# Will this change to a Trainium2 kernel pass its check?

The kernel runs 3 model parts in a row (fnetb, mingru, cerebras) on the 8 cores of one Trainium2 chip. It is written with Tile and Bass and kept as a source tree under src/, which a build step joins into one file. The check builds it, runs it in the instruction-level simulator with the race detector on, and compares the outputs with a reference. The source before the change passes.

## The change

~~~diff
--- a/src/common/banks.py
+++ b/src/common/banks.py
@@ -5,7 +5,7 @@
 COLUMNS = 0
 FLIP = (3, 2)
 MLP, FNETB_OUT, MLP_OUT = (0, 1, 2, 3), (6, 7), (4, 5)
-GATES, GATES_EARLY = (0, 1, 2, 3, 4, 5), (6, 7)
+GATES, GATES_EARLY = (0, 1, 2, 3, 4), (6, 7)
 OUT, OUT_FLIP = (4, 5), (2, 3)
 KEYS = (6, 7, 2, 3)
 CHAIN = (0, 1, 2, 3)
--- a/src/common/consts.py
+++ b/src/common/consts.py
@@ -38,7 +38,13 @@
             nc.vector.memset(table[:], 0.0)
         at = 0
         for name, n, length in columns:
-            nc.scalar.dma_start(out=self.coltab[at : at + n, 0:length], in_=ins[name].rearrange("(n f) -> n f", n=n))
+            if isinstance(n, tuple):
+                spans, n = n, len(n)
+                for i, (first, count) in enumerate(spans):
+                    spot = self.coltab[at + i : at + i + 1, 0:count]
+                    nc.scalar.dma_start(out=spot, in_=ins[name][first : first + count].unsqueeze(0))
+            else:
+                nc.scalar.dma_start(out=self.coltab[at : at + n, 0:length], in_=ins[name].rearrange("(n f) -> n f", n=n))
             self.where[name] = (at, n, length)
             at += n
         assert at <= 128
--- a/src/mingru/config.py
+++ b/src/mingru/config.py
@@ -1,10 +1,11 @@
 from src.common.layer import EIGHT
 D, CH, FF, EPS = 768, 192, 2048, 1e-6
-KD, KF, P, NB = D // 128, FF // 128, 96, 2
+KD, KF = D // 128, FF // 128
+BLOCKS = ((128, 64), (0, 128))
 CHUNKS = 2
 PER = KF // CHUNKS
 SHARDS = {"mingru_w_y": (None, EIGHT), "mingru_w_u": (None, EIGHT), "mingru_w_f": (None, EIGHT), "mingru_b_u": (EIGHT,), "mingru_b_f": (EIGHT,)}
-COLUMNS = [("mingru_b_u", 2, 96), ("mingru_b_f", 2, 96), ("mingru_g_m", 6, 128)]
+COLUMNS = [("mingru_b_u", BLOCKS, 128), ("mingru_b_f", BLOCKS, 128), ("mingru_g_m", 6, 128)]
 LANES = [("mingru_g_a", 6)]
 ROW_PARTS = [[("mingru_b_o", 0, D)]]
 
--- a/src/mingru/flow.py
+++ b/src/mingru/flow.py
@@ -2,9 +2,8 @@
 from src.common.norm import ACT
 from src.common.rows import EARLY
 from src.mingru import gates, mlp
-from src.mingru.config import NB
 def scan(env):
-    gates.bias(env)
+    gates.prepare(env)
     gates.gates(env)
     norm.table(env, ACT.Sqrt)
 def rest(env, between):
--- a/src/mingru/gates.py
+++ b/src/mingru/gates.py
@@ -2,26 +2,31 @@
 from src.common import banks, exchange, pe
 from src.common.pipeline import Pipeline
 from src.common.rows import blocks, places
-from src.mingru.config import KD, NB, P
+from src.mingru.config import BLOCKS, KD
 ALU = mybir.AluOpType
 ACT = mybir.ActivationFunctionType
-def bias(env):
-    env.nc.vector.tensor_scalar(env.arena["m.bf"][:], env.consts.col("mingru_b_f"), 1.5, 0.5, ALU.add, ALU.mult)
-    env.nc.vector.tensor_scalar(env.arena["m.bu"][:], env.consts.col("mingru_b_u"), -1.0, None, ALU.mult)
+def prepare(env):
+    a, nc = env.arena, env.nc
+    nc.vector.tensor_scalar(a["m.bf"][:], env.consts.col("mingru_b_f"), 1.5, 0.5, ALU.add, ALU.mult)
+    nc.vector.tensor_scalar(a["m.bu"][:], env.consts.col("mingru_b_u"), -1.0, None, ALU.mult)
+    first, n = BLOCKS[0]
+    for i, w in enumerate("fy"):
+        nc.vector.tensor_copy(a["m.wfy"][:, :, i, :], a[f"m.w{w}"][:, :, first : first + n])
 class Columns:
     def __init__(self, env, p, i, b, n, shape, before):
         a, slot = env.arena, i % 2
         self.env, self.p, self.i, self.b, self.n, self.shape = env, p, i, b, n, shape
         self.last, self.same = [*before, None, None][:2]
-        self.keep, self.side, self.trail = (a[f"m.{t}{slot}"][:, b, 0:n] for t in ("keep", "side", "trail"))
-        self.feed = a["m.feed"][:, b, 0:n]
+        self.p_ = slice(0, BLOCKS[b][1])
+        self.keep, self.side, self.trail = (a[f"m.{t}{slot}"][self.p_, b, 0:n] for t in ("keep", "side", "trail"))
+        self.feed = a["m.feed"][self.p_, b, 0:n]
     def run(self, who, ins, *marks):
         self.p.wait(who, *marks)
         return self.p.step(who, ins())
     def keep_gate(self, f, product):
-        act, half, b = self.env.nc.scalar.activation, self.env.consts.number[0.5][0:P], self.b
+        act, half, b = self.env.nc.scalar.activation, self.env.consts.number[0.5][self.p_], self.b
         gone = self.same and self.same.scanned
-        bias = self.env.arena["m.bf"][:, b : b + 1]
+        bias = self.env.arena["m.bf"][self.p_, b : b + 1]
         self.f_read = self.run("act", lambda: act(self.keep, f, ACT.Tanh, bias=bias, scale=0.5), product, gone)
         self.kept = self.run("act", lambda: act(self.keep, self.keep, ACT.Identity, bias=half, scale=0.5), self.f_read)
     def side_gate(self, y, product):
@@ -31,48 +36,57 @@
         v, a, b = self.env.nc.vector, self.env.arena, self.b
         feed = lambda: v.scalar_tensor_tensor(self.feed, self.keep, 1.0, u, ALU.subtract, ALU.mult)
         self.u_read = self.run("dve", feed, product, self.kept, self.last and self.last.scanned)
-        first = self.last.trail[:, self.last.n - 1 : self.last.n] if self.last else a["m.bu"][:, b : b + 1]
+        first = self.last.trail[:, self.last.n - 1 : self.last.n] if self.last else a["m.bu"][self.p_, b : b + 1]
         run = lambda: v.tensor_tensor_scan(self.trail, self.keep, self.feed, first, ALU.mult, ALU.subtract)
         self.scanned = self.run("dve", run, self.u_read, self.same and self.same.zed)
-        z, shape, bias = places(a[f"m.z{b}"])[self.i], self.shape, self.env.consts.col("mingru_b_u", b)
+        z, shape, bias = places(a[f"m.z{b}"])[self.i], self.shape, self.env.consts.col("mingru_b_u", b)[self.p_]
         both = lambda: v.scalar_tensor_tensor(z, shape(self.trail), bias, shape(self.side), ALU.add, ALU.mult)
         self.zed = self.run("dve", both, self.scanned, self.y_read)
-NAMES = ("hT", "wy", "wf", "wu", "bf", "bu", "feed", *(f"{t}{i}" for t in ("keep", "side", "trail") for i in range(2)))
-GROUPS = [(b, w) for b in range(NB) for w in ("wf", "wu", "wy")]
-NARROW = {("wf", 0): (0, 0), ("wy", 0): (0, 1), ("wf", 1): (0, 2), ("wy", 1): (0, 3), ("wu", 0): (1, 0), ("wu", 1): (1, 1)}
+NAMES = ("hT", "wy", "wf", "wu", "wfy", "bf", "bu", "feed", *(f"{t}{i}" for t in ("keep", "side", "trail") for i in range(2)))
+GROUPS = [(0, "fy"), (0, "u"), (1, "f"), (1, "u"), (1, "y")]
+NARROW = [(0, 0), (1, 0), (0, 1), (1, 1), (0, 2)]
 def gates(env):
     a = env.arena
-    wide = [a.bank(b, (P, 448)) for b in banks.GATES]
-    narrow = [a.bank(b, (P, 4, 128)) for b in banks.GATES_EARLY]
+    wide = [a.bank(b, (128, 448)) for b in banks.GATES]
+    narrow = [a.bank(b, (128, 4, 128)) for b in banks.GATES_EARLY]
     (n0, shape0, rhs0), (n1, shape1, rhs1), (_, _, rhs2) = blocks(a["m.hT"])
     with Pipeline(env, "gates", [*(a[f"m.{n}"] for n in NAMES), a["k.cols"], a["k.numbers"], *wide]) as p:
         def product(out, g, rhs, start=True):
-            b, w = GROUPS[g]
-            pairs = [(a[f"m.{w}"][:, k, b * P : (b + 1) * P], rhs(k)) for k in range(KD)]
-            return p.step("pe", pe.chain(env, out, pairs, start=start, skip_group_check=True))
-        spots = [NARROW[w, b] for b, w in GROUPS]
-        first = [narrow[i][:, j, :] for i, j in spots]
-        second = [bank[:] for bank in wide]
-        early = [product(shape0(first[g]), g, rhs0, start=spots[g][1] == 0) for g in range(6)]
-        marks = [product(shape1(second[g]), g, rhs1) for g in range(6)]
-        last = [max((m for m, s in zip(early, spots) if s[0] == i), key=lambda m: m.count) for i in range(2)]
-        before = consume(env, p, 0, (n0, shape0), first, [last[i] for i, _ in spots], [()] * NB)
+            (b, w), (first, n) = GROUPS[g], BLOCKS[GROUPS[g][0]]
+            both = w == "fy"
+            weights = lambda k: a["m.wfy"][:, k].rearrange("p i c -> p (i c)") if both else a[f"m.w{w}"][:, k, first : first + n]
+            pairs = [(weights(k), rhs(k)) for k in range(KD)]
+            return p.step("pe", pe.chain(env, out(slice(0, 128 if both else n)), pairs, start=start, skip_group_check=True))
+        spot = lambda g: (lambda rows: shape0(narrow[NARROW[g][0]][rows, NARROW[g][1], :]))
+        second = lambda g: (lambda rows: shape1(wide[g][rows, :]))
+        every = range(len(GROUPS))
+        early = [product(spot(g), g, rhs0, start=NARROW[g][1] == 0) for g in every]
+        marks = [product(second(g), g, rhs1) for g in every]
+        last = [[m for m, (i, _) in zip(early, NARROW) if i == bank][-1] for bank in range(2)]
+        taken = [narrow[i][:, j, :] for i, j in NARROW]
+        before = consume(env, p, 0, (n0, shape0), taken, [last[i] for i, _ in NARROW], [()] * len(BLOCKS))
         for bank, mark in zip(narrow, (before[1][0].y_read, before[1][0].u_read)):
             p.release(bank, mark)
-        before = consume(env, p, 1, (n1, shape1), second, marks, before)
+        taken = [bank[:] for bank in wide]
+        before = consume(env, p, 1, (n1, shape1), taken, marks, before)
         marks = []
         for g, (b, w) in enumerate(GROUPS):
-            p.wait("pe", getattr(before[b][0], f"{w[1]}_read"))
-            marks.append(product(shape1(second[g]), g, rhs2))
-        before = consume(env, p, 2, (n1, shape1), second, marks, before)
-        for b in range(NB):
+            p.wait("pe", getattr(before[b][0], f"{w[-1]}_read"))
+            marks.append(product(second(g), g, rhs2))
+        before = consume(env, p, 2, (n1, shape1), taken, marks, before)
+        for b in range(len(BLOCKS)):
             p.transfer((a[f"m.zall{b}"][:], a[f"m.z{b}"][:]), before[b][0].zed, **exchange.SWAP)
 def consume(env, p, i, columns, inputs, products, before):
     now = []
-    for b in range(NB):
-        one, at = Columns(env, p, i, b, *columns, before[b]), {w: g for g, (c, w) in enumerate(GROUPS) if c == b}
-        for w, gate in (("wf", one.keep_gate), ("wy", one.side_gate), ("wu", one.scan)):
-            gate(inputs[at[w]], products[at[w]])
+    for b, (_, n) in enumerate(BLOCKS):
+        one = Columns(env, p, i, b, *columns, before[b])
+        at = {w: (inputs[g], products[g]) for g, (c, w) in enumerate(GROUPS) if c == b}
+        if "fy" in at:
+            both, product = at["fy"]
+            at.update(f=(both[0:n], product), y=(both[n : 2 * n], product))
+        one.keep_gate(at["f"][0][0:n], at["f"][1])
+        one.side_gate(at["y"][0][0:n], at["y"][1])
+        one.scan(at["u"][0][0:n], at["u"][1])
         now.append((one, *before[b]))
     return now
 
--- a/src/mingru/load.py
+++ b/src/mingru/load.py
@@ -1,8 +1,9 @@
-from src.mingru.config import CHUNKS, FF, P, PER
+from src.mingru.config import BLOCKS, CHUNKS, FF, PER
 def gates(env):
     return [[(env.arena[f"m.w{n}"][:], env.ins[f"mingru_w_{n}"].rearrange("(p k) c -> p k c", p=128))] for n in "yfu"]
 def out(env):
-    return [[(env.arena["m.wo"][:], env.ins["mingru_w_o"].rearrange("(c p) d -> p c d", p=P))]]
+    src = env.ins["mingru_w_o"].rearrange("(r c) d -> c r d", r=8)
+    return [[(env.arena[f"m.wo{b}"][:], src[first : first + n])] for b, (first, n) in enumerate(BLOCKS)]
 def mlp(env, c, parts):
     n, loads = FF // CHUNKS, []
     for w in parts:
--- a/src/mingru/mlp.py
+++ b/src/mingru/mlp.py
@@ -2,19 +2,19 @@
 from src.common import norm, pe
 from src.common.pipeline import Banks, Pipeline
 from src.common.rows import HALVES
-from src.mingru.config import CHUNKS, EPS, KD, NB, PER
+from src.mingru.config import BLOCKS, CHUNKS, EPS, KD, PER
 ALU = mybir.AluOpType
 ACT = mybir.ActivationFunctionType
 def project_out(env, banks, flip_banks):
-    a, nc, wo, x2, hn = env.arena, env.nc, *(env.arena[f"m.{n}"] for n in ("wo", "x2", "hn"))
+    a, nc, x2, hn = env.arena, env.nc, env.arena["m.x2"], env.arena["m.hn"]
     out = [a.bank(b, (128, 384)) for b in banks]
     for n, c in enumerate(HALVES):
         env.consts.add_row(out[n][:], "mingru_b_o", skip=n * 384, start=True)
         nc.tensor.matmul(out[n][:], env.consts.ident[:], a["f.y"][:, c], start=False, stop=False)
-    for b in range(NB):
+    for b in range(len(BLOCKS)):
         for n, c in enumerate(HALVES):
-            pairs = [(a[f"m.zall{b}"][:, r, :], wo[:, NB * r + b, c]) for r in range(8)]
-            pe.chain(env, out[n][:], pairs, start=False, stop=b == NB - 1)
+            pairs = [(a[f"m.zall{b}"][:, r, :], a[f"m.wo{b}"][:, r, c]) for r in range(8)]
+            pe.chain(env, out[n][:], pairs, start=False, stop=b == len(BLOCKS) - 1)
     env.warm(3)
     rstd = norm.rms_scale(env, "m.n1", [o[:] for o in out], [hn[:, c] for c in HALVES], EPS)
     for n, (c, on) in enumerate(zip(HALVES, ("dve", "act"))):
--- a/src/mingru/plan.py
+++ b/src/mingru/plan.py
@@ -1,20 +1,21 @@
 from src.common import norm
 from src.common.arena import BF16, F32, Buf
 from src.common.layer import Layer
-from src.mingru.config import CH, CHUNKS, COLUMNS, D, FF, KD, KF, LANES, NB, P, PER, ROW_PARTS, SHARDS
+from src.mingru.config import BLOCKS, CH, CHUNKS, COLUMNS, D, FF, KD, KF, LANES, PER, ROW_PARTS, SHARDS
 BUFS = [
     *[Buf(f"m.w{n}", (128, KD, CH), BF16) for n in "yfu"],
-    Buf("m.wo", (P, 16, D), BF16),
+    Buf("m.wfy", (128, KD, 2, 64), BF16),
+    *[Buf(f"m.wo{b}", (n, 8, D), BF16) for b, (_, n) in enumerate(BLOCKS)],
     *[Buf(f"m.w{n}{c}", (128, KD, FF // CHUNKS), BF16) for n in ("gate", "up") for c in range(CHUNKS)],
     *[Buf(f"m.wdown{c}", (128, PER, D), BF16) for c in range(CHUNKS)],
-    Buf("m.bf", (P, NB), F32),
-    Buf("m.bu", (P, NB), F32),
+    Buf("m.bf", (128, len(BLOCKS)), F32),
+    Buf("m.bu", (128, len(BLOCKS)), F32),
     Buf("m.hT", (128, 8, D), BF16, pinned="ahead"),
-    Buf("m.feed", (P, NB, 448), F32),
-    *[Buf(f"m.{t}{i}", (P, NB, 448), F32) for t in ("keep", "trail") for i in range(2)],
-    *[Buf(f"m.side{i}", (P, NB, 448), BF16) for i in range(2)],
-    *[Buf(f"m.z{b}", (P, 8, 128), BF16) for b in range(NB)],
-    *[Buf(f"m.zall{b}", (P, 8, 128), BF16, pinned="ahead") for b in range(NB)],
+    Buf("m.feed", (128, len(BLOCKS), 448), F32),
+    *[Buf(f"m.{t}{i}", (128, len(BLOCKS), 448), F32) for t in ("keep", "trail") for i in range(2)],
+    *[Buf(f"m.side{i}", (128, len(BLOCKS), 448), BF16) for i in range(2)],
+    *[Buf(f"m.z{b}", (n, 8, 128), BF16) for b, (_, n) in enumerate(BLOCKS)],
+    *[Buf(f"m.zall{b}", (n, 8, 128), BF16, pinned="ahead") for b, (_, n) in enumerate(BLOCKS)],
     Buf("m.x2", (128, D), F32),
     Buf("m.hn", (128, D), BF16),
     Buf("m.h2T", (128, KD, 128), BF16),
~~~

## Review

The diff sets BLOCKS in src/mingru/config.py so that block 0 holds 64 columns and block 1 holds 128, and rewrites src/mingru/gates.py so that block 0's f and y are fused in one product. What does the old file show about waits, operand partitions and the transfers at its end?

~~~text
$ cat -n src/mingru/gates.py | sed -n '1,80p'
1	from concourse import mybir
2	from src.common import banks, exchange, pe
3	from src.common.pipeline import Pipeline
4	from src.common.rows import blocks, places
5	from src.mingru.config import KD, NB, P
6	ALU = mybir.AluOpType
7	ACT = mybir.ActivationFunctionType
8	def bias(env):
9	    env.nc.vector.tensor_scalar(env.arena["m.bf"][:], env.consts.col("mingru_b_f"), 1.5, 0.5, ALU.add, ALU.mult)
10	    env.nc.vector.tensor_scalar(env.arena["m.bu"][:], env.consts.col("mingru_b_u"), -1.0, None, ALU.mult)
11	class Columns:
12	    def __init__(self, env, p, i, b, n, shape, before):
13	        a, slot = env.arena, i % 2
14	        self.env, self.p, self.i, self.b, self.n, self.shape = env, p, i, b, n, shape
15	        self.last, self.same = [*before, None, None][:2]
16	        self.keep, self.side, self.trail = (a[f"m.{t}{slot}"][:, b, 0:n] for t in ("keep", "side", "trail"))
17	        self.feed = a["m.feed"][:, b, 0:n]
18	    def run(self, who, ins, *marks):
19	        self.p.wait(who, *marks)
20	        return self.p.step(who, ins())
21	    def keep_gate(self, f, product):
22	        act, half, b = self.env.nc.scalar.activation, self.env.consts.number[0.5][0:P], self.b
23	        gone = self.same and self.same.scanned
24	        bias = self.env.arena["m.bf"][:, b : b + 1]
25	        self.f_read = self.run("act", lambda: act(self.keep, f, ACT.Tanh, bias=bias, scale=0.5), product, gone)
26	        self.kept = self.run("act", lambda: act(self.keep, self.keep, ACT.Identity, bias=half, scale=0.5), self.f_read)
27	    def side_gate(self, y, product):
28	        gone = self.same and self.same.zed
29	        self.y_read = self.run("act", lambda: self.env.nc.scalar.activation(self.side, y, ACT.Silu), product, gone)
30	    def scan(self, u, product):
31	        v, a, b = self.env.nc.vector, self.env.arena, self.b
32	        feed = lambda: v.scalar_tensor_tensor(self.feed, self.keep, 1.0, u, ALU.subtract, ALU.mult)
33	        self.u_read = self.run("dve", feed, product, self.kept, self.last and self.last.scanned)
34	        first = self.last.trail[:, self.last.n - 1 : self.last.n] if self.last else a["m.bu"][:, b : b + 1]
35	        run = lambda: v.tensor_tensor_scan(self.trail, self.keep, self.feed, first, ALU.mult, ALU.subtract)
36	        self.scanned = self.run("dve", run, self.u_read, self.same and self.same.zed)
37	        z, shape, bias = places(a[f"m.z{b}"])[self.i], self.shape, self.env.consts.col("mingru_b_u", b)
38	        both = lambda: v.scalar_tensor_tensor(z, shape(self.trail), bias, shape(self.side), ALU.add, ALU.mult)
39	        self.zed = self.run("dve", both, self.scanned, self.y_read)
40	NAMES = ("hT", "wy", "wf", "wu", "bf", "bu", "feed", *(f"{t}{i}" for t in ("keep", "side", "trail") for i in range(2)))
41	GROUPS = [(b, w) for b in range(NB) for w in ("wf", "wu", "wy")]
42	NARROW = {("wf", 0): (0, 0), ("wy", 0): (0, 1), ("wf", 1): (0, 2), ("wy", 1): (0, 3), ("wu", 0): (1, 0), ("wu", 1): (1, 1)}
43	def gates(env):
44	    a = env.arena
45	    wide = [a.bank(b, (P, 448)) for b in banks.GATES]
46	    narrow = [a.bank(b, (P, 4, 128)) for b in banks.GATES_EARLY]
47	    (n0, shape0, rhs0), (n1, shape1, rhs1), (_, _, rhs2) = blocks(a["m.hT"])
48	    with Pipeline(env, "gates", [*(a[f"m.{n}"] for n in NAMES), a["k.cols"], a["k.numbers"], *wide]) as p:
49	        def product(out, g, rhs, start=True):
50	            b, w = GROUPS[g]
51	            pairs = [(a[f"m.{w}"][:, k, b * P : (b + 1) * P], rhs(k)) for k in range(KD)]
52	            return p.step("pe", pe.chain(env, out, pairs, start=start, skip_group_check=True))
53	        spots = [NARROW[w, b] for b, w in GROUPS]
54	        first = [narrow[i][:, j, :] for i, j in spots]
55	        second = [bank[:] for bank in wide]
56	        early = [product(shape0(first[g]), g, rhs0, start=spots[g][1] == 0) for g in range(6)]
57	        marks = [product(shape1(second[g]), g, rhs1) for g in range(6)]
58	        last = [max((m for m, s in zip(early, spots) if s[0] == i), key=lambda m: m.count) for i in range(2)]
59	        before = consume(env, p, 0, (n0, shape0), first, [last[i] for i, _ in spots], [()] * NB)
60	        for bank, mark in zip(narrow, (before[1][0].y_read, before[1][0].u_read)):
61	            p.release(bank, mark)
62	        before = consume(env, p, 1, (n1, shape1), second, marks, before)
63	        marks = []
64	        for g, (b, w) in enumerate(GROUPS):
65	            p.wait("pe", getattr(before[b][0], f"{w[1]}_read"))
66	            marks.append(product(shape1(second[g]), g, rhs2))
67	        before = consume(env, p, 2, (n1, shape1), second, marks, before)
68	        for b in range(NB):
69	            p.transfer((a[f"m.zall{b}"][:], a[f"m.z{b}"][:]), before[b][0].zed, **exchange.SWAP)
70	def consume(env, p, i, columns, inputs, products, before):
71	    now = []
72	    for b in range(NB):
73	        one, at = Columns(env, p, i, b, *columns, before[b]), {w: g for g, (c, w) in enumerate(GROUPS) if c == b}
74	        for w, gate in (("wf", one.keep_gate), ("wy", one.side_gate), ("wu", one.scan)):
75	            gate(inputs[at[w]], products[at[w]])
76	        now.append((one, *before[b]))
77	    return now
~~~

The old file shows narrow banks released at block 1's y_read and u_read, and transfers waiting on zed. The diff makes coltab rows of unequal length in src/common/consts.py. Which entries are cleared, and how are they transposed?

~~~text
$ cat -n src/common/consts.py | sed -n '1,80p'
1	from concourse import bass, mybir
2	from concourse.masks import make_identity
3	from src.common.arena import BF16, F32, Buf
4	ALU = mybir.AluOpType
5	def bufs(rows, lanes):
6	    return [
7	        Buf("k.ident", (128, 128), BF16),
8	        Buf("k.half", (128, 64), BF16),
9	        Buf("k.own", (128, 16), BF16),
10	        Buf("k.fold", (128, 16), BF16),
11	        Buf("k.numbers", (128, 4), F32),
12	        Buf("k.spare", (1, 1), F32),
13	        Buf("k.mark", (1, 1), BF16),
14	        Buf("k.lane", (128, 4), F32),
15	        Buf("k.coltab", (128, 128), BF16),
16	        *[Buf(f"k.lanes{i}", (128, lanes), dtype) for i, dtype in enumerate((BF16, F32))],
17	        Buf("k.cols", (128, 128), F32),
18	        *[Buf(f"k.rows{i}", (n, 768), BF16) for i, n in enumerate(rows)],
19	        *[Buf(f"k.pick{i}", (n, n, 128), BF16) for i, n in enumerate(rows)],
20	    ]
21	class Consts:
22	    def __init__(self, env, columns, lanes, rows):
23	        self.env, arena = env, env.arena
24	        self.ident, self.half, self.own, self.fold = (arena[f"k.{n}"] for n in ("ident", "half", "own", "fold"))
25	        self.coltab, self.cols = arena["k.coltab"], arena["k.cols"]
26	        self.rows, self.pick = ([arena[f"k.{n}{i}"] for i in range(len(rows))] for n in ("rows", "pick"))
27	        self.number = {x: arena["k.numbers"][:, i : i + 1] for i, x in enumerate((0.5, 0.25, 1e-6, 1e-5))}
28	        self.lane = arena["k.lane"]
29	        self.where, self.row_of = {}, {}
30	        make_identity(env.nc, self.ident[:])
31	        self.lanes = [arena[f"k.lanes{i}"] for i in range(2)]
32	        self.load(columns, lanes, rows)
33	        self.matrices()
34	    def load(self, columns, lanes, rows):
35	        nc, ins = self.env.nc, self.env.ins
36	        nc.vector.memset(self.coltab[:], 0.0)
37	        for table in self.rows:
38	            nc.vector.memset(table[:], 0.0)
39	        at = 0
40	        for name, n, length in columns:
41	            nc.scalar.dma_start(out=self.coltab[at : at + n, 0:length], in_=ins[name].rearrange("(n f) -> n f", n=n))
42	            self.where[name] = (at, n, length)
43	            at += n
44	        assert at <= 128
45	        at = 0
46	        for name, n in lanes:
47	            nc.scalar.dma_start(out=self.lanes[0][:, at : at + n], in_=ins[name].rearrange("(p k) -> p k", p=128))
48	            self.where[name] = (at, n)
49	            at += n
50	        for i, layer in enumerate(rows):
51	            for r, parts in enumerate(layer):
52	                c = 0
53	                for name, first, length in parts:
54	                    nc.gpsimd.dma_start(out=self.rows[i][r : r + 1, c : c + length], in_=ins[name][first : first + length].unsqueeze(0))
55	                    self.row_of[name, first] = (i, r, c)
56	                    c += length
57	    def matrices(self):
58	        nc, ident = self.env.nc, self.ident
59	        for x, col in self.number.items():
60	            nc.vector.memset(col, x)
61	        for pick in self.pick:
62	            nc.gpsimd.memset(pick[:], 0.0)
63	            nc.gpsimd.affine_select(
64	                out=pick[:], in_=pick[:], compare_op=ALU.not_equal, fill=1.0, base=0,
65	                pattern=[[-1, pick.shape[1]], [0, 128]], channel_multiplier=1,
66	            )
67	        pid = self.env.index(nc.vector)
68	        nc.vector.tensor_copy(self.half[:], ident[:, bass.ds(pid % 2 * 64, 64)])
69	        own = ident[:].rearrange("p (h s i) -> p h s i", h=2, s=8)[:, :, bass.ds(pid, 1), :]
70	        nc.vector.tensor_copy(self.own[:].rearrange("p (h s i) -> p h s i", h=2, s=1), own)
71	        for w in range(4):
72	            nc.vector.reduce_sum(self.lane[:, w : w + 1], ident[:, w::4], axis=mybir.AxisListType.X)
73	        nc.vector.tensor_copy(self.fold[:], ident[:, 0:16])
74	        for r in range(1, 8):
75	            nc.vector.tensor_add(self.fold[:], self.fold[:], ident[:, 16 * r : 16 * r + 16])
76	    def flip_columns(self, bank):
77	        self.env.nc.tensor.transpose(bank[:], self.coltab[:], self.ident[:])
78	        self.env.nc.vector.tensor_copy(self.cols[:], bank[:])
79	        self.env.nc.vector.tensor_copy(self.lanes[1][:], self.lanes[0][:])
80	    def keep(self):
~~~

Lines 36, 77 and 78 clear, transpose and copy the complete 128 by 128 table, so the short row of block 0 leaves no unwritten bytes. What does col, which the diff slices, return in the rest of src/common/consts.py, and does it use the length?

~~~text
$ cat -n src/common/consts.py | sed -n '80,125p'
80	    def keep(self):
81	        for b in bufs([table.shape[0] for table in self.rows], self.lanes[0].shape[1]):
82	            self.env.arena.touch(b.name)
83	    def col(self, name, i=None):
84	        at, n, *length = self.where[name]
85	        if not length:
86	            return self.lanes[1][:, at : at + n] if i is None else self.lanes[1][:, at + i : at + i + 1]
87	        [length] = length
88	        return self.cols[0:length, at : at + n] if i is None else self.cols[0:length, at + i : at + i + 1]
89	    def add_row(self, out, name, first=0, skip=0, start=False, stop=False):
90	        m, n = out.shape[0], out.free_size()
91	        i, r, c = self.row_of[name, first]
92	        return self.env.nc.tensor.matmul(out, self.pick[i][:, r, 0:m], self.rows[i][:, c + skip : c + skip + n], start=start, stop=stop)
~~~

The diff drops bank 5 from GATES and reshapes tiles and transfers used by helpers. Which lines of src/mingru use the bank sets, SWAP, COLUMNS, m.wo and the z tiles?

~~~text
$ grep -rnE 'banks\.|^def |SWAP|"m\.|m\.z|"mingru|COLUMNS|\bNB\b|wo\b' src/mingru
src/mingru/gates.py:5:from src.mingru.config import KD, NB, P
src/mingru/gates.py:8:def bias(env):
src/mingru/gates.py:9:    env.nc.vector.tensor_scalar(env.arena["m.bf"][:], env.consts.col("mingru_b_f"), 1.5, 0.5, ALU.add, ALU.mult)
src/mingru/gates.py:10:    env.nc.vector.tensor_scalar(env.arena["m.bu"][:], env.consts.col("mingru_b_u"), -1.0, None, ALU.mult)
src/mingru/gates.py:16:        self.keep, self.side, self.trail = (a[f"m.{t}{slot}"][:, b, 0:n] for t in ("keep", "side", "trail"))
src/mingru/gates.py:17:        self.feed = a["m.feed"][:, b, 0:n]
src/mingru/gates.py:24:        bias = self.env.arena["m.bf"][:, b : b + 1]
src/mingru/gates.py:34:        first = self.last.trail[:, self.last.n - 1 : self.last.n] if self.last else a["m.bu"][:, b : b + 1]
src/mingru/gates.py:37:        z, shape, bias = places(a[f"m.z{b}"])[self.i], self.shape, self.env.consts.col("mingru_b_u", b)
src/mingru/gates.py:41:GROUPS = [(b, w) for b in range(NB) for w in ("wf", "wu", "wy")]
src/mingru/gates.py:43:def gates(env):
src/mingru/gates.py:45:    wide = [a.bank(b, (P, 448)) for b in banks.GATES]
src/mingru/gates.py:46:    narrow = [a.bank(b, (P, 4, 128)) for b in banks.GATES_EARLY]
src/mingru/gates.py:47:    (n0, shape0, rhs0), (n1, shape1, rhs1), (_, _, rhs2) = blocks(a["m.hT"])
src/mingru/gates.py:48:    with Pipeline(env, "gates", [*(a[f"m.{n}"] for n in NAMES), a["k.cols"], a["k.numbers"], *wide]) as p:
src/mingru/gates.py:51:            pairs = [(a[f"m.{w}"][:, k, b * P : (b + 1) * P], rhs(k)) for k in range(KD)]
src/mingru/gates.py:59:        before = consume(env, p, 0, (n0, shape0), first, [last[i] for i, _ in spots], [()] * NB)
src/mingru/gates.py:68:        for b in range(NB):
src/mingru/gates.py:69:            p.transfer((a[f"m.zall{b}"][:], a[f"m.z{b}"][:]), before[b][0].zed, **exchange.SWAP)
src/mingru/gates.py:70:def consume(env, p, i, columns, inputs, products, before):
src/mingru/gates.py:72:    for b in range(NB):
src/mingru/config.py:3:KD, KF, P, NB = D // 128, FF // 128, 96, 2
src/mingru/config.py:6:SHARDS = {"mingru_w_y": (None, EIGHT), "mingru_w_u": (None, EIGHT), "mingru_w_f": (None, EIGHT), "mingru_b_u": (EIGHT,), "mingru_b_f": (EIGHT,)}
src/mingru/config.py:7:COLUMNS = [("mingru_b_u", 2, 96), ("mingru_b_f", 2, 96), ("mingru_g_m", 6, 128)]
src/mingru/config.py:8:LANES = [("mingru_g_a", 6)]
src/mingru/config.py:9:ROW_PARTS = [[("mingru_b_o", 0, D)]]
src/mingru/flow.py:5:from src.mingru.config import NB
src/mingru/flow.py:6:def scan(env):
src/mingru/flow.py:10:def rest(env, between):
src/mingru/flow.py:11:    mlp.project_out(env, banks.OUT, banks.OUT_FLIP)
src/mingru/flow.py:14:    mlp.mlp(env, banks.MLP, banks.MLP_OUT)
src/mingru/flow.py:15:    exchange.gather_rows(env, env.arena["m.yall"][:], env.arena["m.y"][EARLY, :])
src/mingru/mlp.py:5:from src.mingru.config import CHUNKS, EPS, KD, NB, PER
src/mingru/mlp.py:8:def project_out(env, banks, flip_banks):
src/mingru/mlp.py:9:    a, nc, wo, x2, hn = env.arena, env.nc, *(env.arena[f"m.{n}"] for n in ("wo", "x2", "hn"))
src/mingru/mlp.py:12:        env.consts.add_row(out[n][:], "mingru_b_o", skip=n * 384, start=True)
src/mingru/mlp.py:14:    for b in range(NB):
src/mingru/mlp.py:16:            pairs = [(a[f"m.zall{b}"][:, r, :], wo[:, NB * r + b, c]) for r in range(8)]
src/mingru/mlp.py:17:            pe.chain(env, out[n][:], pairs, start=False, stop=b == NB - 1)
src/mingru/mlp.py:19:    rstd = norm.rms_scale(env, "m.n1", [o[:] for o in out], [hn[:, c] for c in HALVES], EPS)
(81 lines in all)
~~~

col at lines 83 to 88 gives cols[0:128] for both bias columns; block 0's row is zero past 64. The old gates file wraps products in pe.chain. What does src/common/pe.py return as the instruction that p.step marks, and which start flags does it set?

~~~text
$ cat -n src/common/pe.py | sed -n '1,50p'
1	from concourse import mybir
2	from src.common.arena import BF16, Ring
3	ACT = mybir.ActivationFunctionType
4	ALU = mybir.AluOpType
5	def chain(env, out, pairs, start=True, stop=True, **kw):
6	    pairs = list(pairs)
7	    for i, (lhsT, rhs) in enumerate(pairs):
8	        last = env.nc.tensor.matmul(out, lhsT, rhs, start=start and i == 0, stop=stop and i == len(pairs) - 1, **kw)
9	    return last
10	def flip(env, ring, blocks, rows=128):
11	    n = blocks[0].free_size()
12	    bank = ring.take((128, len(blocks), rows), BF16)
13	    for i, b in enumerate(blocks):
14	        env.nc.tensor.transpose(bank[0:n, i, :], b, env.consts.ident[0:rows, 0:rows])
15	    return bank
16	def scaled(env, out, in_, scale, bias=None, on="act"):
17	    nc = env.nc
18	    if on == "act":
19	        return nc.scalar.activation(out, in_, ACT.Identity, bias=0.0 if bias is None else bias, scale=scale)
20	    if bias is None:
21	        return nc.vector.tensor_scalar_mul(out, in_, scale)
22	    return nc.vector.tensor_scalar(out, in_, scale, bias, ALU.mult, ALU.add)
23	def flip_scaled(env, banks, x, out, gain, bias=None, lanes=False):
24	    col, rows, n = env.consts.col, x.shape[0], x.free_size() // 128
25	    split = n - n // (2 if bias else 3)
26	    blocks = [x[:, k::n] if lanes else x[:, k * 128 : (k + 1) * 128] for k in range(n)]
27	    parts = zip(banks, (blocks[:split], blocks[split:]))
28	    first, second = [flip(env, Ring(env.arena, (bank,)), some, rows) for bank, some in parts]
29	    if bias:
30	        for k in range(split):
31	            scaled(env, out[:, k, :], first[:, k, :], col(gain, k), col(bias, k), "dve")
32	    else:
33	        gains = col(gain)[:, 0:split].unsqueeze(2).to_broadcast([128, split, rows])
34	        env.nc.vector.tensor_mul(out[:, 0:split, :], first[:], gains)
35	    for k in range(split, n):
36	        scaled(env, out[:, k, :], second[:, k - split, :], col(gain, k), col(bias, k) if bias else None)
37	def keep_warm(env, bank, us):
38	    n = int(us * 0.7 / 0.22)
39	    if n > 0:
40	        out, ident = env.arena.bank(bank, (128, 4, 128)), env.consts.ident
41	        for _ in range(n):
42	            env.nc.tensor.matmul(out[:], ident[:], ident[:].unsqueeze(1).to_broadcast([128, 4, 128]), start=True, stop=True)
~~~

The imports of src/mingru/gates.py name src/common/pipeline.py for step, wait, release and transfer. Which semaphores, counts and releases does it hold?

~~~text
$ cat -n src/common/pipeline.py | sed -n '1,80p'
1	from dataclasses import dataclass
2	from src.common import exchange
3	@dataclass(frozen=True)
4	class Mark:
5	    who: str
6	    count: int
7	class Pipeline:
8	    def __init__(self, env, name, tensors):
9	        self.env, self.name, self.tensors = env, name, tensors
10	        self.engines = {"pe": env.nc.tensor, "act": env.nc.scalar, "dve": env.nc.vector, "pool": env.nc.gpsimd}
11	        self.sems, self.counts, self.seen, self.done = env.pipeline_sems(), dict.fromkeys(self.engines, 0), {}, {}
12	        self.early, self.transfers = [], {}
13	    def __enter__(self):
14	        self.section = self.env.tc.tile_critical(name=self.name, done=self.done)
15	        self.section.__enter__()
16	        return self
17	    def __exit__(self, *error):
18	        if error[0] is None:
19	            whole = [t[:] for t in self.tensors]
20	            self.done.update({(self.sems[who], n): whole for who, n in self.counts.items() if n})
21	            self.done.update(self.transfers)
22	            for tensor, mark in self.early:
23	                key = (self.sems[mark.who], mark.count)
24	                self.done[key] = [*self.done.get(key, []), tensor[:]]
25	        return self.section.__exit__(*error)
26	    def release(self, tensor, mark):
27	        self.early.append((tensor, mark))
28	    def transfer(self, pair, *marks, **pattern):
29	        self.wait("pool", *marks)
30	        self.transfers.update(exchange.start(self.env, *pair, **pattern))
31	    def step(self, who, ins):
32	        ins.then_inc(self.sems[who], 1)
33	        self.counts[who] += 1
34	        return Mark(who, self.counts[who])
35	    def wait(self, who, *marks):
36	        for mark in marks:
37	            if mark is not None and self.seen.get((who, mark.who), 0) < mark.count:
38	                self.engines[who].wait_ge(self.sems[mark.who], mark.count)
39	                self.seen[who, mark.who] = mark.count
40	class Banks:
41	    def __init__(self, pipeline, tiles):
42	        self.pipeline, self.tiles, self.readers, self.turn = pipeline, tiles, [()] * len(tiles), 0
43	    def take(self):
44	        slot = self.turn % len(self.tiles)
45	        self.turn += 1
46	        self.pipeline.wait("pe", *self.readers[slot])
47	        return slot, self.tiles[slot]
48	    def read_by(self, slot, *marks):
49	        self.readers[slot] = marks
~~~

The imports of src/mingru/gates.py also name src/common/rows.py for blocks, which shapes the accesses of the banks, and places, which cuts the z tiles. What do these return, and do they fix a partition count?

~~~text
$ cat -n src/common/rows.py | sed -n '1,40p'
1	from concourse import bass
2	LATE, EARLY = slice(0, 112), slice(112, 128)
3	HALVES = (slice(0, 384), slice(384, 768))
4	def own(pid):
5	    span = (lambda first, n: slice(first, first + n)) if isinstance(pid, int) else bass.ds
6	    return ((LATE, span(pid * 112 + 128, 112)), (EARLY, span(pid * 16, 16)))
7	def blocks(hT):
8	    view = hT[:].rearrange("p r (k t) -> p k r t", t=128)
9	    return [
10	        (128, lambda ap: ap.rearrange("p (r t) -> p r t", r=8), lambda k: view[:, k, :, EARLY]),
11	        (448, lambda ap: ap.rearrange("p (r t) -> p r t", r=4), lambda k: view[:, k, 0:4, LATE]),
12	        (448, lambda ap: ap.rearrange("p (r t) -> p r t", r=4), lambda k: view[:, k, 4:8, LATE]),
13	    ]
14	def places(z):
15	    return [z[:, :, EARLY], z[:, 0:4, LATE], z[:, 4:8, LATE]]
~~~

src/common/pe.py lines 7 and 8 set start on the first matmul only. In the diff, bank 7 is started by group 1 on 64 rows, and group 3 then writes 128 rows with start False. Where do the libraries or docs define which partitions a start clears, and what accumulating without one does?

~~~text
$ grep -rnE 'pending.?zero|zero.?region|skip_group_check|accumulat.*(start|stale|unwritten)|start=True' docs
(library or docs, not printed)
~~~

The src/ files read so far do not settle who held banks 6 and 7 before the gates. Which lines over the complete src/ use the sets of src/common/banks.py or call bank?

~~~text
$ grep -rnE 'banks\.[A-Z]|FNETB_OUT|GATES|flip_columns|^[A-Z_, ]+ = .*\(\(?[0-9]|\.bank\(|def bank' src
src/schedule.py:20:    env.fill = fill = Fill(lambda us: pe.keep_warm(env, banks.WARM, us))
src/schedule.py:21:    ring = Ring(a, banks.KEYS)
src/common/arena.py:8:RESTS = (400, 250, 150, 100, 60, 30, 10, 0)
src/common/arena.py:56:    def bank(self, i, shape, dtype=F32):
src/common/arena.py:64:        return self.arena.bank(self.banks[(self.turn - 1) % len(self.banks)], shape, dtype)
src/common/rehearse.py:74:    def bank(self, i, shape, dtype=None):
src/common/banks.py:1:MIX_TABLES = (6, 7)
src/common/banks.py:2:MIX_FIRST = (0, 1, 2, 3, 4, 5)
src/common/banks.py:3:MIX_SECOND = (6, 7)
src/common/banks.py:4:MIX_ROWS = (1, 2)
src/common/banks.py:6:FLIP = (3, 2)
src/common/banks.py:7:MLP, FNETB_OUT, MLP_OUT = (0, 1, 2, 3), (6, 7), (4, 5)
src/common/banks.py:8:GATES, GATES_EARLY = (0, 1, 2, 3, 4, 5), (6, 7)
src/common/banks.py:9:OUT, OUT_FLIP = (4, 5), (2, 3)
src/common/banks.py:10:KEYS = (6, 7, 2, 3)
src/common/banks.py:11:CHAIN = (0, 1, 2, 3)
src/common/banks.py:12:QKV, QKV_FLIP, UP_FLIP, UP = (1, 2, 3), (0, 4, 5), (2, 3, 6), (4, 5)
src/common/banks.py:13:SCORES, WEIGHTS, MIXES = (4, 5, 0), (6, 7), (1, 2, 3)
src/common/rows.py:2:LATE, EARLY = slice(0, 112), slice(112, 128)
src/common/rows.py:3:HALVES = (slice(0, 384), slice(384, 768))
src/common/consts.py:76:    def flip_columns(self, bank):
src/common/pe.py:40:        out, ident = env.arena.bank(bank, (128, 4, 128)), env.consts.ident
src/fnetb/mix.py:20:    acc = [a.bank(b, (128, 2, 128)) for b in banks]
src/fnetb/mix.py:29:    out = [a.bank(b, (128, 384)) for b in banks]
src/fnetb/config.py:4:DOWN = [(0, 8), (8, 16), (16, 19), (19, 22), (22, 24)]
src/fnetb/flow.py:7:    mix.tables(env, banks.MIX_TABLES)
src/fnetb/flow.py:8:    mix.first_product(env, banks.MIX_FIRST)
src/fnetb/flow.py:9:    env.consts.flip_columns(a.bank(banks.COLUMNS, (128, 128), env.consts.coltab.dtype))
src/fnetb/flow.py:10:    y = mix.second_product(env, banks.MIX_SECOND)
src/fnetb/flow.py:11:    mix.row_params(env, banks.MIX_ROWS)
src/fnetb/flow.py:12:    norms.first(env, y, banks.FLIP)
src/fnetb/flow.py:14:    y = mlp.mlp(env, banks.MLP, banks.FNETB_OUT)
src/fnetb/flow.py:17:    norms.second(env, y, banks.FLIP)
src/fnetb/mlp.py:9:    out = [a.bank(b, (128, 384)) for b in banks]
src/fnetb/mlp.py:13:        chunk(env, c, [a.bank(b, (128, 128)) for b in ring], out)
src/mingru/gates.py:40:NAMES = ("hT", "wy", "wf", "wu", "bf", "bu", "feed", *(f"{t}{i}" for t in ("keep", "side", "trail") for i in range(2)))
src/mingru/gates.py:42:NARROW = {("wf", 0): (0, 0), ("wy", 0): (0, 1), ("wf", 1): (0, 2), ("wy", 1): (0, 3), ("wu", 0): (1, 0), ("wu", 1): (1, 1)}
src/mingru/gates.py:45:    wide = [a.bank(b, (P, 448)) for b in banks.GATES]
src/mingru/gates.py:46:    narrow = [a.bank(b, (P, 4, 128)) for b in banks.GATES_EARLY]
src/mingru/flow.py:11:    mlp.project_out(env, banks.OUT, banks.OUT_FLIP)
(58 lines in all)
~~~

The docs grep pointed to docs/trainium-docs/memories/02-psum.md, lines 13, 14 and 105 to 173: a start clears flags per bank and per 32-partition quadrant written. The src grep shows src/fnetb/mlp.py taking (128, 384) tiles; src/fnetb/flow.py:14 gives it FNETB_OUT, banks 6 and 7. Which flags does that mlp leave set in bank 7?

~~~text
$ cat -n src/fnetb/mlp.py | sed -n '1,40p'
1	from concourse import mybir
2	from src.common import pe
3	from src.common.pipeline import Banks, Pipeline
4	from src.common.rows import HALVES
5	from src.fnetb.config import CHUNKS, DOWN, KD, KF, PER
6	ACT = mybir.ActivationFunctionType
7	def mlp(env, ring, banks):
8	    a = env.arena
9	    out = [a.bank(b, (128, 384)) for b in banks]
10	    for n, c in enumerate(HALVES):
11	        env.consts.add_row(out[n][:], "fnetb_b_m0down", skip=n * 384, start=True)
12	    for c in range(CHUNKS):
13	        chunk(env, c, [a.bank(b, (128, 128)) for b in ring], out)
14	    return [o[:] for o in out]
15	def chunk(env, c, tiles, out):
16	    a, nc = env.arena, env.nc
17	    up, hidT, cols = (a[n] for n in (f"f.wup{c}", "f.hidT", "k.cols"))
18	    parts = [(a[f"f.wdown{i}"], first, end) for i, (first, end) in enumerate(DOWN) if c * PER <= first < (c + 1) * PER]
19	    xT, ident = a["f.xT"], env.consts.ident
20	    with Pipeline(env, f"f_mlp{c}", [up, *(w for w, _, _ in parts), xT, hidT, cols, *[ident] * (c == 0), *tiles, *out]) as p:
21	        ring, marks = Banks(p, tiles), []
22	        for i in range(PER):
23	            f, (slot, bank) = c * PER + i, ring.take()
24	            product = p.step("pe", pe.chain(env, bank[:], [(up[:, k, i * 128 : (i + 1) * 128], xT[:, k, :]) for k in range(KD)]))
25	            p.wait("act", product)
26	            bias = env.consts.col("fnetb_b_m0up", f)
27	            marks.append(p.step("act", nc.scalar.activation(hidT[:, f, :], bank[:], ACT.Gelu_apprx_tanh, bias=bias)))
28	            ring.read_by(slot, marks[-1])
29	        for k in range(KD if c == 0 else 0):
30	            spot = out[2 * k // KD][:, k % (KD // 2) * 128 : (k % (KD // 2) + 1) * 128]
31	            nc.tensor.matmul(spot, xT[:, k, :], ident[:], start=False, stop=False)
32	        for f, down, first in [(f, w, first) for w, first, end in parts for f in range(first, end)]:
33	            p.wait("pe", marks[f - c * PER])
34	            for n, half in enumerate(HALVES):
35	                last = nc.tensor.matmul(out[n][:], hidT[:, f, :], down[:, f - first, half], start=False, stop=f == KF - 1)
36	        p.step("pe", last)
~~~

The src grep showed KEYS, with banks 6 and 7, taken as a ring at src/schedule.py:21 and WARM at line 20. Does the ring write bank 7 between the fnetb mlp and the mingru gates?

~~~text
$ cat -n src/schedule.py | sed -n '1,70p'
1	from src.cerebras import attend, flow as cerebras, keys, load as c_load
2	from src.common import banks, norm, pe
3	from src.common.arena import Ring
4	from src.common.fill import Fill
5	from src.common.norm import ACT
6	from src.common.stream import SMALL
7	from src.fnetb import flow as fnetb, load as f_load
8	from src.mingru import flow as mingru, load as m_load
9	from src.outputs import Rows
10	def begin(env):
11	    env.stream.flow(4)
12	    env.stream.run(f_load.inputs(env))
13	    env.stream.flow()
14	    f_load.own_rows(env)
15	def run(env):
16	    with env.tc.manual_schedule():
17	        stages(env)
18	def stages(env):
19	    a, stream = env.arena, env.stream
20	    env.fill = fill = Fill(lambda us: pe.keep_warm(env, banks.WARM, us))
21	    ring = Ring(a, banks.KEYS)
22	    stream.run(f_load.weights(env))
23	    stream.flow(8, SMALL)
24	    stream.run(m_load.gates(env))
25	    env.warm(8)
26	    stream.run(m_load.out(env))
27	    fnetb.run(env)
28	    fnetb.hand_over(env)
29	    env.warm(11)
30	    stream.flow(8)
31	    stream.run(m_load.mlp(env, 0, ("gate",)) + c_load.keys(env, 0) + c_load.keys(env, 1))
32	    stream.flow(6, SMALL)
33	    stream.run(m_load.mlp(env, 0, ("up",)))
34	    stream.flow(8, SMALL)
35	    stream.run(m_load.mlp(env, 1, ("gate", "up")))
36	    stream.flow(8)
37	    stream.run(m_load.mlp(env, 0, ("down",)) + m_load.mlp(env, 1, ("down",)))
38	    for h in range(3):
39	        fill.add(keys.flip(env, h, ring))
40	    mingru.scan(env)
41	    outputs = [Rows(env, 0, "f.y"), Rows(env, 1, "m.y")]
42	    outputs[0].collect()
43	    fill(11.5)
44	    env.warm(1)
45	    def between():
46	        stream.seen(a["m.h2T"][:])
47	        attend.clear_mask(env)
48	        stream.run(c_load.keys(env, 2))
49	        stream.flow(6, SMALL)
50	        stream.run(c_load.qkv(env))
51	    mingru.rest(env, between)
52	    norm.table(env, ACT.Sqrt)
53	    fill(12)
54	    env.warm(3)
55	    cerebras.chain(env, outputs)
56	    for name in ("f.y", "m.y"):
57	        a.touch(name)
~~~

The docs grep named docs/trainium-docs/memories/02-psum.md lines 124 to 173 for the quadrants and the simulator's rules. Does an add onto flags left by an earlier tile raise an error in the simulator when the group check is skipped, or does it give numbers?

~~~text
$ cat -n docs/trainium-docs/memories/02-psum.md | sed -n '124,175p'
(library or docs, not printed)
~~~

The PSUM page says a start clears flags only on the quadrants written, and that adding onto another tensor's bytes raises even with the group check skipped. The fnetb mlp sets flags on columns 0 to 383 of bank 7. src/schedule.py runs the fill at line 43, after the scan at line 40. Does the check stop at the first matmul of group 3?

## Verdict

1. The change makes the blocks 64 and 128 columns wide. The early tile in bank 7 holds group 1 (u, block 0, rows 0 to 63, start True) and group 3 (u, block 1, rows 0 to 127, start False).
2. Before, both groups wrote P = 96 rows (old lines 45 to 52), so the first start cleared the flags of every quadrant that the second wrote.
3. Now the start clears quadrants 0 and 1 only. Group 3 also writes quadrants 2 and 3, columns 128 to 255, uncleared.
4. src/fnetb/mlp.py:9-11 and 35 wrote 128 rows by 384 columns in bank 7 (FNETB_OUT), which sets those flags. The fill in src/schedule.py:43 comes after the scan. WARM's bank and the end of src/fnetb/flow.py were not read, so a clear in between is open, but unlikely.
5. pe.chain passes skip_group_check, which does not silence the refusal to add onto a different tensor's bytes. The likely result is an error at group 3's first matmul, a bad read, before any comparison.
6. Bank 6 is safe: group 0 starts on 128 rows. Releases follow block 1's y_read and u_read, the last readers. The coltab memset at src/common/consts.py:36 covers the short row. Waits for f and y in block 0 follow y_read, after f_read on act.
7. Open, weighed lower: arena placement, the exchange with 64 rows, and the partition shift of y.

Forecast: bad read.

## The check

~~~text
tile_stack_fnetb_mingru_cerebras.py: 38 modules, 1439 lines
E   concourse.bass_interp.WorkerFailure: Worker process crashed during simulation: 1 (exit code 1), 3 (exit code 1), 4 (exit code 1), 5 (exit code 1), 7 (exit code 1), 8 (exit code 1)
E   Worker 1 raised RuntimeError: Attempt to read data for psum tensor bank7_45_1321 (id: 45) accessed memory that's potentially conflicting with
E     - bank7_22_725 (debug: Some(OpDebugInfo(OpDebugInfoData { op_name: None, tensorizer_id: None, filename: Some("tile_stack_fnetb_mingru_cerebras.py"), lineno: Some(95), bass_funcname: Some("common_arena__Arena.bank"), kernel_name: Some("test_tile_stack_fnetb_mingru_cerebras:timed_kernel"), 
E    [len(self.mem_ids) = 116]
E   caused by RuntimeError: in instruction I-1349: OpDebugInfo(OpDebugInfoData { op_name: None, tensorizer_id: None, filename: Some("tile_stack_fnetb_mingru_cerebras.py"), lineno: Some(769), bass_funcname: Some("common_pe__chain"), kernel_name: Some("test_tile_stack_fnetb_mingru_cerebras:timed_kernel"), 
E   (The other workers' errors are in this exception's `raised`, and on stderr.)
1 failed
~~~

## Finding the cause

The check stopped with a conflict in bank 7: tensor bank7_45_1321 against bank7_22_725, in pe.chain, so the first matmul of group 3 is the likely place. Does check.log name the partitions, the shapes or the calling lines of instruction I-1349 and the two tensors?

~~~text
$ grep -rnE 'I-1349|bank7_|partition|src/mingru|src/fnetb' check.log
18:RuntimeError: in instruction I-1349: OpDebugInfo(OpDebugInfoData { op_name: None, tensorizer_id: None, filename: Some("tile_stack_fnetb_mingru_cerebras.py"), lineno: Some(769), bass_funcname: Some("common_pe__chain"), kernel_name: Some("test_tile_stack_fnetb_mingru_cerebras:timed_k
34:RuntimeError: Attempt to read data for psum tensor bank7_45_1321 (id: 45) accessed memory that's potentially conflicting with
38:RuntimeError: in instruction I-1349: OpDebugInfo(OpDebugInfoData { op_name: None, tensorizer_id: None, filename: Some("tile_stack_fnetb_mingru_cerebras.py"), lineno: Some(769), bass_funcname: Some("common_pe__chain"), kernel_name: Some("test_tile_stack_fnetb_mingru_cerebras:timed_k
54:RuntimeError: Attempt to read data for psum tensor bank7_45_1321 (id: 45) accessed memory that's potentially conflicting with
58:RuntimeError: in instruction I-1349: OpDebugInfo(OpDebugInfoData { op_name: None, tensorizer_id: None, filename: Some("tile_stack_fnetb_mingru_cerebras.py"), lineno: Some(769), bass_funcname: Some("common_pe__chain"), kernel_name: Some("test_tile_stack_fnetb_mingru_cerebras:timed_k
74:RuntimeError: Attempt to read data for psum tensor bank7_45_1321 (id: 45) accessed memory that's potentially conflicting with
78:RuntimeError: in instruction I-1349: OpDebugInfo(OpDebugInfoData { op_name: None, tensorizer_id: None, filename: Some("tile_stack_fnetb_mingru_cerebras.py"), lineno: Some(769), bass_funcname: Some("common_pe__chain"), kernel_name: Some("test_tile_stack_fnetb_mingru_cerebras:timed_k
94:RuntimeError: Attempt to read data for psum tensor bank7_45_1321 (id: 45) accessed memory that's potentially conflicting with
98:RuntimeError: in instruction I-1349: OpDebugInfo(OpDebugInfoData { op_name: None, tensorizer_id: None, filename: Some("tile_stack_fnetb_mingru_cerebras.py"), lineno: Some(769), bass_funcname: Some("common_pe__chain"), kernel_name: Some("test_tile_stack_fnetb_mingru_cerebras:timed_k
114:RuntimeError: Attempt to read data for psum tensor bank7_45_1321 (id: 45) accessed memory that's potentially conflicting with
118:RuntimeError: in instruction I-1349: OpDebugInfo(OpDebugInfoData { op_name: None, tensorizer_id: None, filename: Some("tile_stack_fnetb_mingru_cerebras.py"), lineno: Some(769), bass_funcname: Some("common_pe__chain"), kernel_name: Some("test_tile_stack_fnetb_mingru_cerebras:timed_
134:RuntimeError: Attempt to read data for psum tensor bank7_45_1321 (id: 45) accessed memory that's potentially conflicting with
151:E   Worker 1 raised RuntimeError: Attempt to read data for psum tensor bank7_45_1321 (id: 45) accessed memory that's potentially conflicting with
[cut]
~~~

The same output leaves open whether another use of bank 7 lies between fnetb's out tile and the gates. Which lines of src/common/banks.py and src/common/arena.py set WARM and name the banks, and which lines over src/ use WARM?

~~~text
$ grep -rnE 'WARM|f"bank|keep_warm' src
src/schedule.py:20:    env.fill = fill = Fill(lambda us: pe.keep_warm(env, banks.WARM, us))
src/common/arena.py:58:        return self.psum.tile(list(shape), dtype, name=f"bank{i}_{self.count}", offset=i * BANK)
src/common/banks.py:14:WARM = 1
src/common/pe.py:37:def keep_warm(env, bank, us):
~~~

The PSUM page showed that a later start clears flags and leaves data. In the changed src/mingru/gates.py, which line sets start for the early products, and does any reader of bank 7 run before its last product?

~~~text
$ cat -n src/mingru/gates.py | sed -n '46,92p'
46	GROUPS = [(0, "fy"), (0, "u"), (1, "f"), (1, "u"), (1, "y")]
47	NARROW = [(0, 0), (1, 0), (0, 1), (1, 1), (0, 2)]
48	def gates(env):
49	    a = env.arena
50	    wide = [a.bank(b, (128, 448)) for b in banks.GATES]
51	    narrow = [a.bank(b, (128, 4, 128)) for b in banks.GATES_EARLY]
52	    (n0, shape0, rhs0), (n1, shape1, rhs1), (_, _, rhs2) = blocks(a["m.hT"])
53	    with Pipeline(env, "gates", [*(a[f"m.{n}"] for n in NAMES), a["k.cols"], a["k.numbers"], *wide]) as p:
54	        def product(out, g, rhs, start=True):
55	            (b, w), (first, n) = GROUPS[g], BLOCKS[GROUPS[g][0]]
56	            both = w == "fy"
57	            weights = lambda k: a["m.wfy"][:, k].rearrange("p i c -> p (i c)") if both else a[f"m.w{w}"][:, k, first : first + n]
58	            pairs = [(weights(k), rhs(k)) for k in range(KD)]
59	            return p.step("pe", pe.chain(env, out(slice(0, 128 if both else n)), pairs, start=start, skip_group_check=True))
60	        spot = lambda g: (lambda rows: shape0(narrow[NARROW[g][0]][rows, NARROW[g][1], :]))
61	        second = lambda g: (lambda rows: shape1(wide[g][rows, :]))
62	        every = range(len(GROUPS))
63	        early = [product(spot(g), g, rhs0, start=NARROW[g][1] == 0) for g in every]
64	        marks = [product(second(g), g, rhs1) for g in every]
65	        last = [[m for m, (i, _) in zip(early, NARROW) if i == bank][-1] for bank in range(2)]
66	        taken = [narrow[i][:, j, :] for i, j in NARROW]
67	        before = consume(env, p, 0, (n0, shape0), taken, [last[i] for i, _ in NARROW], [()] * len(BLOCKS))
68	        for bank, mark in zip(narrow, (before[1][0].y_read, before[1][0].u_read)):
69	            p.release(bank, mark)
70	        taken = [bank[:] for bank in wide]
71	        before = consume(env, p, 1, (n1, shape1), taken, marks, before)
72	        marks = []
73	        for g, (b, w) in enumerate(GROUPS):
74	            p.wait("pe", getattr(before[b][0], f"{w[-1]}_read"))
75	            marks.append(product(second(g), g, rhs2))
76	        before = consume(env, p, 2, (n1, shape1), taken, marks, before)
77	        for b in range(len(BLOCKS)):
78	            p.transfer((a[f"m.zall{b}"][:], a[f"m.z{b}"][:]), before[b][0].zed, **exchange.SWAP)
79	def consume(env, p, i, columns, inputs, products, before):
80	    now = []
81	    for b, (_, n) in enumerate(BLOCKS):
82	        one = Columns(env, p, i, b, *columns, before[b])
83	        at = {w: (inputs[g], products[g]) for g, (c, w) in enumerate(GROUPS) if c == b}
84	        if "fy" in at:
85	            both, product = at["fy"]
86	            at.update(f=(both[0:n], product), y=(both[n : 2 * n], product))
87	        one.keep_gate(at["f"][0][0:n], at["f"][1])
88	        one.side_gate(at["y"][0][0:n], at["y"][1])
89	        one.scan(at["u"][0][0:n], at["u"][1])
90	        now.append((one, *before[b]))
91	    return now
~~~

check.log names the tensors and I-1349 in pe.chain but neither partitions nor the caller. WARM is bank 1, so the warm-up leaves bank 7 alone. Line 63 sets start by column slot, and consume at line 67 waits for the last product of each bank, so no reader precedes it. Does the check pass when each early product starts its own group?

The message names bank7_45_1321, read inside pe.chain and last written through bank7_22_725, most likely the fnetb output tile of src/fnetb/mlp.py:9. In src/mingru/gates.py:63 start is True only for slot 0 of a bank. In bank 7 that is group 1, u of block 0, whose 64 rows clear the written flags of partitions 0 to 63. Group 3, u of block 1, then writes 128 rows into slot 1, columns 128 to 255, with start False. On partitions 64 to 127 the flags left by the fnetb matmuls are still set, so its first matmul would add onto foreign bytes. BLOCKS in src/mingru/config.py set it off: block 0 now has 64 rows and block 1 has 128. Each chain ends before the next begins, so a start per product clears only flags and keeps finished data.

~~~diff
--- a/src/mingru/gates.py
+++ b/src/mingru/gates.py
@@ -60,7 +60,7 @@
         spot = lambda g: (lambda rows: shape0(narrow[NARROW[g][0]][rows, NARROW[g][1], :]))
         second = lambda g: (lambda rows: shape1(wide[g][rows, :]))
         every = range(len(GROUPS))
-        early = [product(spot(g), g, rhs0, start=NARROW[g][1] == 0) for g in every]
+        early = [product(spot(g), g, rhs0) for g in every]
         marks = [product(second(g), g, rhs1) for g in every]
         last = [[m for m, (i, _) in zip(early, NARROW) if i == bank][-1] for bank in range(2)]
         taken = [narrow[i][:, j, :] for i, j in NARROW]
~~~

The conflict in bank 7 should disappear, since group 3 clears the flags of all four quadrants itself. The kernel likely passes; the parts not yet run, the exchange of a 64-row tile and the partition shift of y, are what could still fail.

~~~text
tile_stack_fnetb_mingru_cerebras.py: 38 modules, 1439 lines
Relative error of output 0 in the simulator: 3.515e-03
Relative error of output 1 in the simulator: 5.828e-03
Relative error of output 2 in the simulator: 7.009e-03
1 passed
~~~

## Why

In src/mingru/gates.py the early products share banks 6 and 7, and the changed line 63 gave start=True only to slot 0. In bank 7 that was group 1 (u of block 0), 64 rows; group 3 (u of block 1) then wrote 128 rows with start=False. On rows 64 to 127 no start had come since the fnetb output tile was written, so group 3 would add onto that tile's bytes. The check stopped in pe.chain: bank7_45_1321 conflicted with bank7_22_725. The printed messages name neither group nor rows, but changing only the start flags, so that each early product starts itself, made the check pass.

In these runs, the early products of bank 7 held where a start in that bank, their own or an earlier one, had covered all the rows they wrote, and failed where the only start covered 64 rows and a later product wrote 128.

Read before the verdict: src/mingru/gates.py:1-80, src/common/consts.py:1-80, src/common/consts.py:80-125, src/common/pe.py:1-50, src/common/pipeline.py:1-80, src/common/rows.py:1-40, src/fnetb/mlp.py:1-40, src/schedule.py:1-70, docs/trainium-docs/memories/02-psum.md:124-175.
